# Will this change to a Trainium2 kernel pass its check?

The kernel runs 3 model parts in a row (fnetl, yuan, dsdec) on the 8 cores of one Trainium2 chip. It is written with Tile and Bass and kept as a source tree under src/, which a build step joins into one file. The check builds it, runs it in the instruction-level simulator with the race detector on, and compares the outputs with a reference. The source before the change passes.

## The change

~~~diff
--- a/src/common/plan.py
+++ b/src/common/plan.py
@@ -86,7 +86,8 @@
     "V": ("D", 3840, (128, 3, 256), bf),
     "P": ("D", 5376, (128, 2, 3, 320), bf),
     "QK": ("D", 9216, (128, 4, 320), bf),
-    "AB": ("D", 11776, (128, 2, 2, 320), bf),
+    "AB0": ("D", 11776, (128, 2, 2, 320), bf),
+    "AB1": ("W6", 0, (128, 2, 2, 320), bf),
     "MIX": ("D", 14336, (128, 2, 320), bf),
     "X2": ("W1", 0, (128, 16, 40), f32),
     "GT": ("W2", 0, (128, 2, 2, 320), bf),
--- a/src/yuan/attend.py
+++ b/src/yuan/attend.py
@@ -81,15 +81,13 @@
         p.raw(j)
     s.ends(pe, *a.get("GZ", "WK", "WQ"))
     p.scale_tables()
-    p.product(0)
-    p.product(1)
+    for j in range(4):
+        p.product(j)
     p.turn(0)
     p.turn(1)
     p.turn_leaves(0, act)
     p.turn_leaves(1, act)
     p.rates(4)
-    p.product(2)
-    p.product(3)
     p.turn(2)
     p.turn_leaves(2, act)
     dve.hold(nc.tensor, p.by_block)
--- a/src/yuan/project.py
+++ b/src/yuan/project.py
@@ -30,10 +30,8 @@
     def product(self, j):
         kit, nc, a = self.kit, self.kit.nc, self.kit.arena
         kit.pe.hold(nc.vector, self.full[j])
-        if j >= 2:
-            kit.pe.hold(nc.vector, self.turns[j - 2])
         for c in range(2):
-            ins = nc.vector.tensor_tensor(a["AB"][:, j % 2, c, :], a.bank(RAW[j], T), a["CRS"][:, c, :], MULT)
+            ins = nc.vector.tensor_tensor(a[f"AB{j // 2}"][:, j % 2, c, :], a.bank(RAW[j], T), a["CRS"][:, c, :], MULT)
         self.products.append(kit.dve.tick(ins))
     def rates(self, bank):
         kit, nc = self.kit, self.kit.nc
@@ -49,7 +47,7 @@
             line, count = self.turned[j - 2]
             line.hold(nc.tensor, count)
         kit.dve.hold(nc.tensor, self.products[j])
-        out, ab = a.bank(TURNED[j], T), a["AB"][:, j % 2]
+        out, ab = a.bank(TURNED[j], T), a[f"AB{j // 2}"][:, j % 2]
         nc.tensor.matmul(out, a["CB"][:, :128], ab[:, 0, :], start=True, stop=False)
         ins = nc.tensor.matmul(out, a["CB"][:, TURN_Y : TURN_Y + 128], ab[:, 1, :], start=False, stop=True)
         self.turns.append(kit.pe.tick(ins))
--- a/src/yuan/stage_attention.py
+++ b/src/yuan/stage_attention.py
@@ -17,8 +17,8 @@
         act.hold(nc.tensor, mixed)
         evacuate.by_receiver(kit, s, KD, attend.OUTPUT, product, per_part=8, tokens=ROWS)
         s.last()
-        s.ends(pe, *a.get("AB", "QK", "V", "P", "PTT", "MIX", "WO", "CB", "RATEZ", "IDF"))
+        s.ends(pe, *a.get("AB0", "AB1", "QK", "V", "P", "PTT", "MIX", "WO", "CB", "RATEZ", "IDF"))
         s.ends(act, *a.get("QK", "V", "P", "PTT", "MIX", "STAT"))
-        s.ends(dve, *a.get("AB", "COS2", "SIN2", "RATEZ", "CRS", "QK", "V", "P", "PTT", "STAT"))
+        s.ends(dve, *a.get("AB0", "AB1", "COS2", "SIN2", "RATEZ", "CRS", "QK", "V", "P", "PTT", "STAT"))
         s.ends_all(pe, act, dve)
 
~~~

## Review

The change splits tile AB into AB0 in region D and AB1 in region W6 at offset 0, and moves product(2) and product(3) ahead of turn(0). Which other tiles does src/common/plan.py place in W6 and D, and how are places turned into memory?

~~~text
$ cat -n src/common/plan.py | sed -n '80,150p'
80	    "LNZ": ("K", 4960, (128, 80), f32),
81	    "RATEZ": ("W9", 0, (128, 8, 40), f32),
82	    "CRS": ("W1", 0, (128, 2, 320), f32),
83	    "GZ": ("C", 2560, (128, 8, 320), bf),
84	    "GZC": ("C", 7680, (128, 8, 320), bf),
85	    "PTT": ("D", 0, (128, 2, 3, 320), bf),
86	    "V": ("D", 3840, (128, 3, 256), bf),
87	    "P": ("D", 5376, (128, 2, 3, 320), bf),
88	    "QK": ("D", 9216, (128, 4, 320), bf),
89	    "AB": ("D", 11776, (128, 2, 2, 320), bf),
90	    "MIX": ("D", 14336, (128, 2, 320), bf),
91	    "X2": ("W1", 0, (128, 16, 40), f32),
92	    "GT": ("W2", 0, (128, 2, 2, 320), bf),
93	    "RATE": ("W7", 0, (128, 8, 40), f32),
94	    "SQ2": ("W2", 2560, (128, 16, 40), bf),
95	    "H2T0": ("W2", 3840, (128, 8, 40), bf),
96	    "H2T1": ("W2", 4480, (128, 8, 40), bf),
97	    "HID": ("W6", 0, (128, 6, 320), bf),
98	    "SG": ("W9", 0, (128, 2, 320), bf),
99	    "Y1T": ("W8", 0, (128, 8, 40, 2), bf),
100	    "Y1G": ("B", 0, (80, 8, 1024), bf),
101	    "Y1R": ("W11", 0, (80, 1024), bf),
102	    "XM": ("W11", 0, (128, 16, 24), bf),
103	    "P240": ("W7", 0, (128, 8, 24), bf),
104	    "P241": ("W7", 384, (128, 8, 24), bf),
105	    "WG3": ("A", 0, (128, 16, 684), bf),
106	    "WU3": ("A", 21888, (128, 16, 684), bf),
107	    "LATT0": ("B", 0, (128, 4, 1024), bf),
108	    "LATT1": ("B", 8192, (128, 4, 1024), bf),
109	    "LATT2": ("B", 16384, (128, 4, 1024), bf),
110	    "ROTT0": ("B", 24576, (128, 1024), bf),
111	    "ROTT1": ("B", 26624, (128, 1024), bf),
112	    "ROTT2": ("B", 28672, (128, 1024), bf),
113	    "WQ3": ("D", 0, (128, 16, 384), bf),
114	    "WKV": ("D", 12288, (128, 16, 72), bf),
115	    "LAT0": ("F", 0, (128, 8, 512), bf),
116	    "LAT1": ("F", 8192, (128, 8, 512), bf),
117	    "LAT2": ("F", 16384, (128, 8, 512), bf),
118	    "ROT0": ("F", 24576, (128, 8, 64), bf),
119	    "ROT1": ("F", 25600, (128, 8, 64), bf),
120	    "ROT2": ("F", 26624, (128, 8, 64), bf),
121	    "WUK": ("H", 0, (128, 4, 256), bf),
122	    "WUV": ("H", 2048, (128, 4, 256), bf),
123	    "WUKT": ("B", 30720, (128, 2, 512), bf),
124	    "WO3": ("H", 4096, (128, 2, 2048), bf),
125	    "GX0": ("W2", 0, (128, 8, 192), bf),
126	    "GX1": ("W2", 3072, (128, 8, 192), bf),
127	    "X3T": ("W12", 0, (128, 16, 24), bf),
128	    "GO0": ("OUT", 0, (128, 8, 192), bf),
129	    "GO1": ("OUT", 3072, (128, 8, 192), bf),
130	    "SQQ": ("W9", 0, (128, 16, 24), bf),
131	    "HQ0": ("W9", 768, (128, 8, 24), bf),
132	    "HQ1": ("W9", 1152, (128, 8, 24), bf),
133	    "X4": ("W1", 0, (128, 16, 24), f32),
134	    "DR": ("W2", 0, (128, 576), f32),
135	    "SQ3": ("W2", 2560, (128, 16, 24), bf),
136	    "H3T": ("W2", 3840, (128, 16, 24), bf),
137	    "PR": ("W6", 0, (128, 1040), bf),
138	    "PRT": ("W6", 2080, (128, 9, 96), bf),
139	    "CTX": ("W6", 3808, (128, 512), bf),
140	    "OS0": ("W7", 0, (128, 8, 24), bf),
141	    "OS1": ("W7", 384, (128, 8, 24), bf),
142	    "Y2T": ("W8", 0, (128, 8, 24, 2), bf),
143	    "SG3": ("W9", 0, (128, 6, 24), bf),
144	    "GT3": ("W2", 0, (128, 2, 6, 24), f32),
145	    "FR0": ("F", 0, (128, 8, 192), bf),
146	    "FR1": ("F", 3072, (128, 8, 192), bf),
147	    "FS0": ("W9", 576, (128, 8, 24), bf),
148	    "FS1": ("W9", 960, (128, 8, 24), bf),
149	    "HID3": ("W9", 1344, (128, 6, 24), bf),
150	    "Y2R0": ("W11", 0, (48, 512), bf),
~~~

HID lies in W6 at 0, and PR, PRT and CTX also lie in W6. Lines 81 to 150 do not show how places become memory. How does the attention phase order raw scores, products, turns and leaves in src/yuan/attend.py?

~~~text
$ cat -n src/yuan/attend.py | sed -n '1,80p'
1	from concourse import mybir
2	from src.common.constants import CAUSAL
3	from src.yuan.config import T, TT
4	from src.yuan.project import Projection, keys, queries
5	ACTF, ALU, AX = mybir.ActivationFunctionType, mybir.AluOpType, mybir.AxisListType
6	SCORES = ((0, 1, 2), (3, 5, 6))
7	TURNED, MIXED = (0, 2), (1, 3)
8	OUTPUT = (4, 7, 0, 5, 6, 1, 2, 3)
9	AHEAD = 6
10	STARTS = (0, 320, 520)
11	class Head:
12	    def __init__(self, kit, head):
13	        self.kit, self.head = kit, head
14	        stat = kit.arena["STAT"][:, 16 + 16 * head : 32 + 16 * head]
15	        self.low, self.total, self.rate = (stat[:, 3 * j : 3 * j + 3] for j in range(3))
16	        self.scored, self.found, self.raised, self.scaled = [], [], [], []
17	    def weights(self, i):
18	        first, rows = TT[i]
19	        return self.kit.arena["P"][:rows, self.head, i, : first + rows]
20	    def score(self):
21	        kit, nc, a = self.kit, self.kit.nc, self.kit.arena
22	        k, q, ident = keys(kit, self.head), queries(kit, self.head), a["CB"]
23	        for i, (first, rows) in enumerate(TT):
24	            s = a.bank(SCORES[self.head][i], first + rows, rows=rows)
25	            nc.tensor.matmul(s, q[:, first : first + rows], k[:, : first + rows], start=True, stop=False)
26	            causal = ident[:rows, CAUSAL : CAUSAL + rows]
27	            ins = nc.tensor.matmul(s[:, first : first + rows], ident[:rows, :rows], causal, start=False, stop=True)
28	            self.scored.append(kit.pe.tick(ins))
29	    def maxima(self):
30	        kit, nc = self.kit, self.kit.nc
31	        for i, (first, rows) in enumerate(TT):
32	            kit.pe.hold(nc.vector, self.scored[i])
33	            s = kit.arena.bank(SCORES[self.head][i], first + rows, rows=rows)
34	            self.found.append(kit.dve.tick(nc.vector.tensor_reduce(self.low[:rows, i : i + 1], s, AX.X, ALU.max, negate=True)))
35	    def exponentials(self):
36	        kit, nc = self.kit, self.kit.nc
37	        for i, (first, rows) in enumerate(TT):
38	            kit.dve.hold(nc.scalar, self.found[i])
39	            s = kit.arena.bank(SCORES[self.head][i], first + rows, rows=rows)
40	            ins = nc.scalar.activation(
41	                self.weights(i), s, ACTF.Exp, bias=self.low[:rows, i : i + 1], accum_out=self.total[:rows, i : i + 1]
42	            )
43	            self.raised.append(kit.act.tick(ins))
44	    def normalise(self):
45	        kit, nc = self.kit, self.kit.nc
46	        for i, (_, rows) in enumerate(TT):
47	            kit.act.hold(nc.vector, self.raised[i])
48	            kit.dve.tick(nc.vector.reciprocal(self.rate[:rows, i : i + 1], self.total[:rows, i : i + 1]))
49	        for i, (_, rows) in enumerate(TT):
50	            kit.dve.hold(nc.vector, kit.dve.n - 2 + i if i == 0 else kit.dve.n)
51	            w = self.weights(i)
52	            self.scaled.append(kit.dve.tick(nc.vector.tensor_scalar_mul(w, w, self.rate[:rows, i : i + 1])))
53	    def turn(self):
54	        kit, nc, a = self.kit, self.kit.nc, self.kit.arena
55	        flat = a.bank(TURNED[self.head], 600, dtype=mybir.dt.bfloat16)
56	        for i, (first, rows) in enumerate(TT):
57	            kit.dve.hold(nc.tensor, self.scaled[i])
58	            for j in range(i + 1):
59	                at, cols = STARTS[j] + first - TT[j][0], TT[j][1]
60	                block = a["P"][:rows, self.head, i, TT[j][0] : TT[j][0] + cols]
61	                ins = nc.tensor.transpose(flat[:cols, at : at + rows], block, a["CB"][:rows, :rows])
62	        return kit.pe.tick(ins)
63	    def turned_leave(self, full, line, engine):
64	        kit, a = self.kit, self.kit.arena
65	        copy = kit.nc.scalar.copy if line is kit.act else kit.nc.vector.tensor_copy
66	        flat = a.bank(TURNED[self.head], 600, dtype=mybir.dt.bfloat16)
67	        kit.pe.hold(engine, full)
68	        for j, (first, rows) in enumerate(TT):
69	            ins = copy(a["PTT"][:rows, self.head, j, : T - first], flat[:rows, STARTS[j] : STARTS[j] + T - first])
70	        return line.tick(ins)
71	    def mix(self):
72	        a, out = self.kit.arena, self.kit.arena.bank(MIXED[self.head], T)
73	        for j, (first, rows) in enumerate(TT):
74	            v = a["V"][:rows, j, 128 * self.head : 128 * self.head + 128]
75	            ins = self.kit.nc.tensor.matmul(out[:, first:], v, a["PTT"][:rows, self.head, j, : T - first], start=j == 0, stop=j == 2)
76	        return self.kit.pe.tick(ins)
77	def run(kit, s, output):
78	    nc, a, pe, act, dve = kit.nc, kit.arena, kit.pe, kit.act, kit.dve
79	    p, heads = Projection(kit, s), [Head(kit, 0), Head(kit, 1)]
80	    for j in range(4):
~~~

What waits and banks do raw, product, turn, turn_leaves and rates use in src/yuan/project.py?

~~~text
$ cat -n src/yuan/project.py | sed -n '1,80p'
1	from concourse import mybir
2	from src.common.constants import TURN_Y
3	from src.yuan.config import KZ, SCALE, T, TT
4	MULT = mybir.AluOpType.mult
5	ORDER = (("WK", 0), ("WQ", 0), ("WK", 1), ("WQ", 1))
6	RAW, TURNED = (0, 1, 2, 3), (6, 7, 6, 7)
7	VALUES = ((4, 0), (4, 256), (7, 0))
8	class Projection:
9	    def __init__(self, kit, s):
10	        self.kit, a = kit, kit.arena
11	        self.z = a["GZ"][:].rearrange("p r (k t) -> p r k t", k=KZ)
12	        self.full, self.products, self.turns, self.turned, self.values_full, self.values_out = [], [], [], [], [], []
13	        by_block = a["GZC"][:].rearrange("p k (r t) -> p k r t", r=8)
14	        self.by_block = kit.dve.tick(kit.nc.vector.tensor_copy(by_block, self.z.rearrange("p r k t -> p k r t")))
15	        s.ends(kit.dve, *a.get("GZ", "GZC"))
16	        self.rate = a["RATEZ"][:].rearrange("p r t -> p (r t)")
17	        self.column = a["STAT"][:, 56:59]
18	    def raw(self, j):
19	        name, head = ORDER[j]
20	        out = self.kit.arena.bank(RAW[j], T)
21	        for k in range(KZ):
22	            w = self.kit.arena[name][:, k, 128 * head : 128 * head + 128]
23	            ins = self.kit.nc.tensor.matmul(out, w, self.z[:, :, k, :], start=k == 0, stop=k == KZ - 1)
24	        self.full.append(self.kit.pe.tick(ins))
25	    def scale_tables(self):
26	        for c, table in enumerate(self.kit.arena.get("COS2", "SIN2")):
27	            ins = self.kit.nc.vector.tensor_tensor(self.kit.arena["CRS"][:, c, :], table[:], self.rate, MULT)
28	        self.kit.dve.tick(ins)
29	        self.kit.dve.chain()
30	    def product(self, j):
31	        kit, nc, a = self.kit, self.kit.nc, self.kit.arena
32	        kit.pe.hold(nc.vector, self.full[j])
33	        if j >= 2:
34	            kit.pe.hold(nc.vector, self.turns[j - 2])
35	        for c in range(2):
36	            ins = nc.vector.tensor_tensor(a["AB"][:, j % 2, c, :], a.bank(RAW[j], T), a["CRS"][:, c, :], MULT)
37	        self.products.append(kit.dve.tick(ins))
38	    def rates(self, bank):
39	        kit, nc = self.kit, self.kit.nc
40	        out = kit.arena.bank(bank, len(TT))
41	        for i, (first, count) in enumerate(TT):
42	            ins = nc.tensor.matmul(out[:count, i : i + 1], self.rate[:1, first : first + count], kit.arena["IDF"][:1, :1], start=True, stop=True)
43	        kit.pe.hold(nc.scalar, kit.pe.tick(ins))
44	        nc.scalar.copy(self.column[:120, 0:2], out[:120, 0:2])
45	        self.rates_out = kit.act.tick(nc.scalar.copy(self.column[:80, 2:3], out[:80, 2:3]))
46	    def turn(self, j):
47	        kit, nc, a = self.kit, self.kit.nc, self.kit.arena
48	        if j >= 2:
49	            line, count = self.turned[j - 2]
50	            line.hold(nc.tensor, count)
51	        kit.dve.hold(nc.tensor, self.products[j])
52	        out, ab = a.bank(TURNED[j], T), a["AB"][:, j % 2]
53	        nc.tensor.matmul(out, a["CB"][:, :128], ab[:, 0, :], start=True, stop=False)
54	        ins = nc.tensor.matmul(out, a["CB"][:, TURN_Y : TURN_Y + 128], ab[:, 1, :], start=False, stop=True)
55	        self.turns.append(kit.pe.tick(ins))
56	    def turn_leaves(self, j, line):
57	        kit, nc = self.kit, self.kit.nc
58	        out, scale = kit.arena.bank(TURNED[j], T), SCALE if ORDER[j][0] == "WQ" else 1.0
59	        kit.pe.hold(line.engine, self.turns[j])
60	        scaled = nc.scalar.mul if line is kit.act else nc.vector.tensor_scalar_mul
61	        self.turned.append((line, line.tick(scaled(kit.arena["QK"][:, j, :], out, scale))))
62	    def values(self, i):
63	        kit, (first, count), (bank, at) = self.kit, TT[i], VALUES[i]
64	        out = kit.arena.bank(bank, 256, rows=count, at=at)
65	        for k in range(KZ):
66	            z = kit.arena["GZC"][:, k, first : first + count]
67	            ins = kit.nc.tensor.matmul(out, z, kit.arena["WV"][:, k, :], start=k == 0, stop=k == KZ - 1)
68	        self.values_full.append(kit.pe.tick(ins))
69	    def values_leave(self, i, line):
70	        kit, nc, count, (bank, at) = self.kit, self.kit.nc, TT[i][1], VALUES[i]
71	        kit.pe.hold(line.engine, self.values_full[i])
72	        kit.act.hold(line.engine, self.rates_out)
73	        scaled = nc.scalar.mul if line is kit.act else nc.vector.tensor_scalar_mul
74	        ins = scaled(kit.arena["V"][:count, i, :], kit.arena.bank(bank, 256, rows=count, at=at), self.column[:count, i : i + 1])
75	        self.values_out.append((line, line.tick(ins)))
76	def keys(kit, head):
77	    return kit.arena["QK"][:, ORDER.index(("WK", head)), :]
78	def queries(kit, head):
79	    return kit.arena["QK"][:, ORDER.index(("WQ", head)), :]
~~~

Lines 30 to 37 of project.py show that the wait on turns[j - 2] guarded the reuse of AB by products 2 and 3; turn(j) waits for products[j] at line 51. In which order does run() issue products, turns, values and scores, and which holds does it place?

~~~text
$ cat -n src/yuan/attend.py | sed -n '77,150p'
77	def run(kit, s, output):
78	    nc, a, pe, act, dve = kit.nc, kit.arena, kit.pe, kit.act, kit.dve
79	    p, heads = Projection(kit, s), [Head(kit, 0), Head(kit, 1)]
80	    for j in range(4):
81	        p.raw(j)
82	    s.ends(pe, *a.get("GZ", "WK", "WQ"))
83	    p.scale_tables()
84	    p.product(0)
85	    p.product(1)
86	    p.turn(0)
87	    p.turn(1)
88	    p.turn_leaves(0, act)
89	    p.turn_leaves(1, act)
90	    p.rates(4)
91	    p.product(2)
92	    p.product(3)
93	    p.turn(2)
94	    p.turn_leaves(2, act)
95	    dve.hold(nc.tensor, p.by_block)
96	    act.hold(nc.tensor, p.rates_out)
97	    p.values(0)
98	    p.values_leave(0, act)
99	    act.hold(nc.tensor, p.turned[1][1])
100	    dve.hold(nc.tensor, p.products[2])
101	    heads[0].score()
102	    heads[0].maxima()
103	    p.turn(3)
104	    p.turn_leaves(3, dve)
105	    heads[0].exponentials()
106	    act.hold(nc.tensor, p.values_out[0][1])
107	    p.values(1)
108	    p.values_leave(1, act)
109	    act.hold(nc.tensor, p.turned[2][1])
110	    dve.hold(nc.tensor, p.turned[3][1])
111	    heads[1].score()
112	    heads[1].maxima()
113	    heads[1].exponentials()
114	    p.values(2)
115	    s.ends(pe, *a.get("GZC", "WV"))
116	    heads[0].normalise()
117	    p.values_leave(2, dve)
118	    act.hold(nc.tensor, heads[0].raised[0])
119	    full = heads[0].turn()
120	    turned = heads[0].turned_leave(full, act, nc.scalar)
121	    heads[1].normalise()
122	    for line, count in p.values_out:
123	        line.hold(nc.tensor, count)
124	    act.hold(nc.tensor, turned)
125	    mixed = heads[0].mix()
126	    full = heads[1].turn()
127	    turned = heads[1].turned_leave(full, dve, nc.vector)
128	    pe.hold(nc.scalar, mixed)
129	    act.hold(nc.tensor, act.tick(nc.scalar.copy(a["MIX"][:, 0, :], a.bank(MIXED[0], T))))
130	    for m in range(AHEAD // 2):
131	        output(0, m)
132	    dve.hold(nc.tensor, turned)
133	    pe.hold(nc.scalar, heads[1].mix())
134	    for m in range(AHEAD // 2, AHEAD):
135	        output(0, m)
136	    return act.tick(nc.scalar.copy(a["MIX"][:, 1, :], a.bank(MIXED[1], T)))
~~~

Lines 80 to 134 show no DVE instruction between products 1 and 2, so the DVE issue order is unchanged and the dropped wait on turns remains to be weighed. Where over the whole of src/ are AB, and the W6 tiles HID, PR, PRT and CTX, named, and where is any region or the place table used?

~~~text
$ grep -rnE '"AB"|"AB|"HID"|"PR"|"PRT"|"CTX"|"W6"|PLACES|REGIONS' src
src/schedule.py:75:    send(*(scatter_rows(a["CTX"][32 * b : 32 * b + 16, :], a["GC"][8 * b : 8 * b + 8]) for b in range(3)))
src/common/arena.py:2:from src.common.plan import PLACES, REGIONS
src/common/arena.py:8:        total = sum(REGIONS.values())
src/common/arena.py:12:        for name, size in REGIONS.items():
src/common/arena.py:21:            region, offset, shape, dtype = PLACES[name]
src/common/arena.py:25:            assert offset + size <= REGIONS[region], (name, offset + size, REGIONS[region])
src/common/plan.py:3:REGIONS = {
src/common/plan.py:15:    "W6": 4864,
src/common/plan.py:23:PLACES = {
src/common/plan.py:89:    "AB": ("D", 11776, (128, 2, 2, 320), bf),
src/common/plan.py:97:    "HID": ("W6", 0, (128, 6, 320), bf),
src/common/plan.py:137:    "PR": ("W6", 0, (128, 1040), bf),
src/common/plan.py:138:    "PRT": ("W6", 2080, (128, 9, 96), bf),
src/common/plan.py:139:    "CTX": ("W6", 3808, (128, 512), bf),
src/dsdec/stage_attend.py:55:        ins = nc.scalar.activation(a["PR"][:ROWS, cols], bank, ACTF.Exp, bias=low, accum_out=total[:, i : i + 1])
src/dsdec/stage_attend.py:61:    fresh = dve.tick(nc.vector.tensor_scalar_mul(a["PD"][:ROWS, :], a["CB"][:ROWS, BLOCKS : BLOCKS + 3], a["PR"][:ROWS, 1024:1025]))
src/dsdec/stage_attend.py:65:    ident, prt = a["CB"], a["PRT"]
src/dsdec/stage_attend.py:72:            ins = nc.tensor.transpose(turned[:, ROWS * t : ROWS * t + ROWS], a["PR"][:ROWS, at : at + 128], ident[:ROWS, :ROWS])
src/dsdec/stage_attend.py:111:        act.tick(nc.scalar.mul(a["CTX"][:ROWS, :], a.bank(6, 512, rows=ROWS), rate))
src/dsdec/stage_attend.py:112:        s.ends(act, a["CTX"])
src/dsdec/stage_attend.py:115:        s.ends(pe, *a.get("QP", "GQ", "CB", "LNB", "M3", "KT", "LNT", "PR", "PD", "PRT", "LAT0", "LAT1", "LAT2"))
src/dsdec/stage_attend.py:116:        s.ends(act, *a.get("QP", "DR", "STAT", "EPS", "PR", "PRT"))
src/dsdec/stage_attend.py:117:        s.ends(dve, *a.get("QP", "KT", "LNB", "GCR", "LNT", "STAT", "PR", "PD", "PRT", "CB"))
src/yuan/project.py:36:            ins = nc.vector.tensor_tensor(a["AB"][:, j % 2, c, :], a.bank(RAW[j], T), a["CRS"][:, c, :], MULT)
src/yuan/project.py:52:        out, ab = a.bank(TURNED[j], T), a["AB"][:, j % 2]
src/yuan/stage_ffn.py:57:                nc.vector.tensor_tensor(a["HID"][64 : 64 + count, m, :], gated, scaled[:, 1, :], MULT)
src/yuan/stage_ffn.py:58:            made.append(dve.tick(nc.vector.tensor_tensor(a["HID"][:count, m, :], gated, scaled[:, 1, :], MULT)))
src/yuan/stage_ffn.py:69:                    nc.tensor.matmul(out, a["WDN"][:, k, cols(m)], a["HID"][:, k, :], start=k == 0, stop=False)
src/yuan/stage_ffn.py:73:                nc.tensor.matmul(out, a["WDN"][half, len(FT) - 1, cols(m)], a["HID"][half, len(FT) - 1, :], start=False, stop=True)
src/yuan/stage_ffn.py:86:        s.ends(pe, *a.get("HID", "WDN"))
src/yuan/stage_ffn.py:88:        s.ends(dve, *a.get("SG", "HID", "XM"))
src/yuan/stage_attention.py:20:        s.ends(pe, *a.get("AB", "QK", "V", "P", "PTT", "MIX", "WO", "CB", "RATEZ", "IDF"))
src/yuan/stage_attention.py:22:        s.ends(dve, *a.get("AB", "COS2", "SIN2", "RATEZ", "CRS", "QK", "V", "P", "PTT", "STAT"))
~~~

Outside AB, HID is written at stage_ffn.py lines 57 and 58, and the PR, PRT and CTX uses are in src/dsdec/stage_attend.py and schedule.py line 75. How does src/common/arena.py allocate regions, allow overlaps and interpret names?

~~~text
$ cat -n src/common/arena.py | sed -n '1,70p'
1	from concourse import mybir
2	from src.common.plan import PLACES, REGIONS
3	BANK = 512
4	SIZE = {mybir.dt.bfloat16: 2, mybir.dt.float32: 4}
5	class Arena:
6	    def __init__(self, nc):
7	        self.nc, self.placed = nc, {}
8	        total = sum(REGIONS.values())
9	        nc.alloc_sbuf_tensor("arena", [128, total], mybir.dt.uint8, align_bytes=64)
10	        base = nc.sbuf_base - total
11	        self.start = {}
12	        for name, size in REGIONS.items():
13	            self.start[name] = base
14	            base += size
15	        self.touched = set()
16	        self.used = set()
17	        self.banks = [nc.alloc_psum_tensor(f"bank{i}", [128, BANK], mybir.dt.float32) for i in range(8)]
18	    def __getitem__(self, name):
19	        self.used.add(name)
20	        if name not in self.placed:
21	            region, offset, shape, dtype = PLACES[name]
22	            size = SIZE[dtype]
23	            for n in shape[1:]:
24	                size *= n
25	            assert offset + size <= REGIONS[region], (name, offset + size, REGIONS[region])
26	            self.placed[name] = self.nc.alloc_sbuf_tensor_at(name, list(shape), dtype, offset=self.start[region] + offset)
27	        return self.placed[name]
28	    def get(self, *names):
29	        return [self[name] for name in names]
30	    def bank(self, i, cols, *, rows=128, at=0, dtype=mybir.dt.float32):
31	        self.touched.add(i)
32	        whole = self.banks[i][:]
33	        return (whole if dtype == mybir.dt.float32 else whole.bitcast(dtype))[:rows, at : at + cols]
~~~

arena.py lines 18 to 27 place a tile at region start plus offset with only a size assertion, so line 25 admits 2560 bytes of AB1 in 4864. Who reads arena.used and arena.touched, and where are hold, tick, ends, ends_all and last defined?

~~~text
$ grep -rnE '\.used|\.touched|def (hold|tick|chain|ends|ends_all|last|section|after|begins|free|wait|get)\b|class ' src
src/common/section.py:1:class Section:
src/common/section.py:8:        self.kit.arena.touched.clear()
src/common/section.py:9:        self.kit.arena.used.clear()
src/common/section.py:13:    def ends(self, line, *tensors):
src/common/section.py:15:    def ends_all(self, *lines):
src/common/section.py:17:            self.ends(line, *(self.kit.arena.banks[i] for i in sorted(self.kit.arena.touched)))
src/common/section.py:20:    def last(self):
src/common/section.py:29:        missing = {name for name in self.kit.arena.used if self.kit.arena.placed[name].name not in listed}
src/common/kit.py:6:class Kit:
src/common/kit.py:18:    def section(self, name):
src/common/arena.py:5:class Arena:
src/common/arena.py:15:        self.touched = set()
src/common/arena.py:16:        self.used = set()
src/common/arena.py:19:        self.used.add(name)
src/common/arena.py:28:    def get(self, *names):
src/common/arena.py:31:        self.touched.add(i)
src/common/lines.py:1:class Line:
src/common/lines.py:6:    def tick(self, instruction):
src/common/lines.py:10:    def hold(self, engine, count=None):
src/common/lines.py:12:    def chain(self):
src/common/stream.py:7:class Stream:
src/common/stream.py:54:    def hold(self, engine, *keys):
src/common/exchange.py:7:class Part(NamedTuple):
src/common/exchange.py:23:class Exchange:
src/build.py:43:class Module:
src/build.py:112:            self.edit(n.lineno, line.index(n.name.encode(), line.index(b"class " if isinstance(n, ast.ClassDef) else b"def ", n.col_offset) + 4), n.name, self.prefix + n.name)
src/dsdec/stage_queries.py:8:class Queries:
src/yuan/project.py:8:class Projection:
src/yuan/prepare.py:6:class FoldHalves:
src/yuan/attend.py:11:class Head:
~~~

The results point to src/common/section.py lines 1 to 29 as reader of arena.used and touched, with hold and tick in src/common/lines.py. What does a section record at its end, and does it make any engine wait at entry?

~~~text
$ cat -n src/common/section.py | sed -n '1,60p'
1	class Section:
2	    def __init__(self, kit, name):
3	        self.kit, self.done = kit, {}
4	        self.guard = kit.tc.tile_critical(name=name, done=self.done)
5	    def __enter__(self):
6	        for line in self.kit.lines:
7	            line.n = 0
8	        self.kit.arena.touched.clear()
9	        self.kit.arena.used.clear()
10	        self.kit.stream.enter(self)
11	        self.guard.__enter__()
12	        return self
13	    def ends(self, line, *tensors):
14	        self.at(line.sem, line.n, tensors)
15	    def ends_all(self, *lines):
16	        for line in lines:
17	            self.ends(line, *(self.kit.arena.banks[i] for i in sorted(self.kit.arena.touched)))
18	    def at(self, sem, value, tensors):
19	        self.done.setdefault((sem, value), []).extend(t[:] for t in tensors)
20	    def last(self):
21	        for line in self.kit.lines:
22	            if line.n:
23	                line.chain()
24	                line.tick(line.engine.nop())
25	                self.at(line.sem, line.n, ())
26	    def __exit__(self, *exc):
27	        self.kit.stream.close()
28	        listed = {t.name for tensors in self.done.values() for t in tensors}
29	        missing = {name for name in self.kit.arena.used if self.kit.arena.placed[name].name not in listed}
30	        assert exc[0] or not missing, f"done= leaves out {sorted(missing)}: the section would drain"
31	        for line in self.kit.lines:
32	            assert exc[0] or not line.n or (line.sem, line.n) in self.done, "last() is missing"
33	        return self.guard.__exit__(*exc)
~~~

section.py lines 13 to 33 record semaphore values per tensor in done and assert that each used name is listed; lines 6 and 7 reset line.n at entry, and section.py itself places no wait there. In what order does src/schedule.py run the stages around yuan_attention and its W6 neighbours?

~~~text
$ cat -n src/schedule.py | sed -n '1,80p'
1	from concourse import mybir
2	from src.common.exchange import gather, scatter, scatter_rows, scatter_tokens, to_root
3	from src.common.kit import Kit
4	from src.dsdec import config as dsdec_config
5	from src.dsdec import loads as dsdec_loads
6	from src.dsdec import stage_attend, stage_cache, stage_out, stage_queries
7	from src.dsdec import stage_ffn as dsdec_ffn
8	from src.dsdec import stage_finish as dsdec_finish
9	from src.fnetl import config as fnetl_config
10	from src.fnetl import loads as fnetl_loads
11	from src.fnetl import stage_ffn, stage_norm, stage_rows
12	from src.yuan import config as yuan_config
13	from src.yuan import loads as yuan_loads
14	from src.yuan import prepare, stage_attention, stage_finish
15	from src.yuan import stage_ffn as yuan_ffn
16	from src.yuan import stage_norm as yuan_norm
17	def spec():
18	    return {**fnetl_config.SPEC, **yuan_config.SPEC, **dsdec_config.SPEC}
19	def flat(t):
20	    return t[:].rearrange("p m t -> p (m t)")
21	def run(tc, ins, outs):
22	    kit = Kit(tc, ins, outs)
23	    kit.stream.plan(
24	        fnetl_loads.plan(kit), yuan_loads.plan(kit), dsdec_loads.sequence(kit, 1), dsdec_loads.sequence(kit, 0),
25	        yuan_loads.gate_up(kit, 0)[2:], yuan_loads.gate_up(kit, 1), yuan_loads.down(kit), dsdec_loads.sequence(kit, 2),
26	        dsdec_loads.plan(kit),
27	    )
28	    fnetl(kit)
29	    yuan(kit)
30	    dsdec(kit)
31	    assert not kit.stream.pending, kit.stream.pending[0].key
32	def halves(kit, name):
33	    return (gather(flat(kit.arena[f"{name}{part}"]), kit.arena[f"IN{part}"][:]) for part in range(2))
34	def scatter_parts(kit):
35	    return (scatter(kit.arena[f"OUT{part}"][:], kit.arena[f"SUM{part}"][:]) for part in range(2))
36	def store(kit, engine, out, rows):
37	    for _ in kit.exchange.on_root([engine.engine]):
38	        engine.dma_start(out, rows)
39	def fnetl(kit):
40	    a, exchange = kit.arena, kit.exchange
41	    stage_rows.run(kit)
42	    exchange.send(*halves(kit, "X1B"))
43	    stage_ffn.run(kit)
44	    with exchange.over(*a.get("SUM0", "SUM1", "GZ", "RATEZ")):
45	        exchange.send(*scatter_parts(kit))
46	        prepare.turn_angles(kit, (4, 5))
47	        stage_norm.run(kit)
48	        exchange.send(gather(flat(a["ZR"]), a["GZ"][:]), gather(a["LNZ"][:, 40:80], a["RATEZ"][:]))
49	def yuan(kit):
50	    a, exchange, send = kit.arena, kit.exchange, kit.exchange.send
51	    with exchange.over(*a.get("SUM0", "SUM1", "IN0", "IN1", "RATE")):
52	        stage_attention.run(kit)
53	        send(*scatter_parts(kit))
54	        stage_cache.turn(kit, 1)
55	        yuan_norm.run(kit)
56	        exchange.start(*halves(kit, "H2T"), gather(a["LNR"][:, 80:120], a["RATE"][:]))
57	        stage_cache.turn(kit, 0)
58	        exchange.arrive(1, block=True)
59	        yuan_ffn.first(kit)
60	        exchange.arrive()
61	    send(to_root(a["Y0R"][:80, :], a["Y0G"][:], lambda r: a["Y0G"][:, r, :]))
62	    store(kit, kit.nc.gpsimd, kit.outs[0][:, :].rearrange("(r p) f -> p r f", r=8), a["Y0G"][:])
63	    yuan_ffn.run(kit)
64	    last_rows = [gather(flat(a[f"P24{part}"]), a[f"GX{part}"][:]) for part in range(2)]
65	    rows = [scatter(a[f"OUT{part}"][:], a[f"IN{part}"][:]) for part in range(2)]
66	    send(*(x for pair in zip(last_rows, rows) for x in pair))
67	def dsdec(kit):
68	    nc, a, send = kit.nc, kit.arena, kit.exchange.send
69	    stage_cache.run(kit)
70	    stage_queries.first(kit)
71	    stage_queries.run(kit)
72	    send(scatter_tokens(a["QS"][:], a["GQ"][:]))
73	    stage_attend.run(kit)
74	    kit.tc.no_sync_barrier()
75	    send(*(scatter_rows(a["CTX"][32 * b : 32 * b + 16, :], a["GC"][8 * b : 8 * b + 8]) for b in range(3)))
76	    stage_out.run(kit)
77	    rows = to_root(a["Y1R"][:], a["Y1G"][:], lambda r: a["Y1G"][:, r, :])
78	    sums = [to_root(flat(a[f"FS{h}"]), a[f"FR{h}"][:], lambda r, h=h: a[f"FR{h}"][:, r, :], own=False) for h in range(2)]
79	    products = [gather(flat(a[f"OS{h}"]), a[f"GO{h}"][:]) for h in range(2)]
80	    with kit.exchange.over(*a.get("GO0", "GO1", "Y1G"), *(part.dst for part in sums)):
~~~

schedule.py lines 41 to 63 run fnetl, then stage_attention, stage_cache.turn, yuan_norm and yuan_ffn, so HID comes after AB1 in source order. Which pages in docs describe tile_critical, its done values and how raw tensors at shared addresses are ordered?

~~~text
$ grep -rnE 'tile_critical|done=|alloc_sbuf_tensor_at' docs
(library or docs, not printed)
~~~

The search pointed to docs/trainium-docs/programming-models/02-tile.md lines 118 to 160, on section bodies, done values and aliases. What does that page say an engine waits for on entry, and which accesses to aliases are left unordered, so that AB1 before HID can be decided?

~~~text
$ cat -n docs/trainium-docs/programming-models/02-tile.md | sed -n '116,172p'
(library or docs, not printed)
~~~

For sections with done, the page counts tensors as aliases when alloc_sbuf_tensor_at put them on common bytes with differing name arguments. Tile then keeps accesses to them in order outside section bodies and at their edges; the kernel has to list true values in done and to order the instructions of a body itself. What result does the check give for the changed kernel?

## Verdict

1. The change puts products 2 and 3 into AB1 at W6, issues them before turn(0), and drops the DVE wait on turns[j - 2]. That wait guarded AB's reused halves; each product now has its own half, so no overwrite remains.
2. Read after write: project.py line 51 still holds PE on products[j], and j // 2 with j % 2 selects the written half.
3. PSUM: product(j) waits for full[j]. Scores overwrite banks 0 to 2 after products[2] (attend.py line 100), and bank 3 after turned[3] on DVE (line 110), issued after product 3. Banks 6 and 7 keep project.py lines 48 to 50.
4. Counts and deadlock: DVE issued nothing between products 1 and 2, so its tick order is unchanged. All raw matmuls precede turn(0) on PE, so products wait on no later PE work.
5. Heaviest risk, memory: AB1 takes 2 * 2 * 320 * 2 = 2560 of 4864 bytes and shares W6 with HID, PR and PRT. HID is written in yuan_ffn, PR and PRT in dsdec's stage_attend, all after attention. Tile orders such aliases at section edges, and the changed ends list AB0 and AB1 on pe and dve after last(), satisfying section.py line 30. AB0 keeps AB's bytes in D.

Forecast: passes.

## The check

~~~text
tile_stack_fnetl_yuan_dsdec.py: 39 modules, 1973 lines
Relative error of output 0 in the simulator: 2.732e-03
Relative error of output 1 in the simulator: 6.046e-03
Relative error of output 2 in the simulator: 7.238e-03
1 passed
~~~

## What the pass rests on

The check printed 1 passed, with relative errors of 2.732e-03, 6.046e-03 and 7.238e-03, so the forecast of a pass held. Does the check fail, and by which message, once AB1 is placed back on the bytes of AB0 at D 11776 while the dropped wait stays dropped?

Placing AB1 on bytes apart from AB0 is what stands in for the dropped DVE wait on turns[j - 2]. With AB1 at D 11776, product(2) writes the bytes that turn(0) reads, and product(3) those of turn(1). DVE then waits for full[2] and full[3], both ticked on PE ahead of turn(0), so nothing orders the DVE writes behind the PE reads; aliases are not ordered inside a section body. The race detector should report a RaceCondition between tensor_tensor on DVE and a matmul on PE.

~~~diff
--- a/src/common/plan.py
+++ b/src/common/plan.py
@@ -87,7 +87,7 @@
     "P": ("D", 5376, (128, 2, 3, 320), bf),
     "QK": ("D", 9216, (128, 4, 320), bf),
     "AB0": ("D", 11776, (128, 2, 2, 320), bf),
-    "AB1": ("W6", 0, (128, 2, 2, 320), bf),
+    "AB1": ("D", 11776, (128, 2, 2, 320), bf),
     "MIX": ("D", 14336, (128, 2, 320), bf),
     "X2": ("W1", 0, (128, 16, 40), f32),
     "GT": ("W2", 0, (128, 2, 2, 320), bf),
~~~

Data race: the build is accepted, and the race detector likely stops the run with a RaceCondition between a DVE product written through AB1 and a PE turn reading the same bytes through AB0.

~~~text
tile_stack_fnetl_yuan_dsdec.py: 39 modules, 1973 lines
E   concourse.bass_interp.WorkerRaceCondition: Worker process crashed during simulation: 1 (exit code 1), 2 (exit code 1), 3 (exit code 1), 4 (exit code 1), 5 (exit code 1), 6 (exit code 1), 7 (exit code 1), 8 (exit code 1)
E   Worker 1 raised bass_rust.RaceCondition: Single-core race (core 0)
E   WRITE(timed_kernel/AB1_1213) without proper synchronization with prior op WRITE(timed_kernel/AB0_1206) which is DVE instruction #69, but this WRITE is only synchronized with DVE instructions through #68.
E   Prior Instruction I-1207 : DVE TensorTensor wait:S[line_pe]>=43 out=[dt.bfloat16@timed_kernel/AB0_1206_set:[[1280, 128], [1, 320]]] in=[dt.float32@bank0_set:[[512, 128], [1, 320]], dt.float32@timed_kernel/CRS_1201_set:[[640, 128], [1, 320]]] op=AluOpType.mult  layer=timed_kernel
E   Current Instruction I-1214 : DVE TensorTensor wait:S[line_pe]>=46 out=[dt.bfloat16@timed_kernel/AB1_1213_set:[[1280, 128], [1, 320]]] in=[dt.float32@bank2_set:[[512, 128], [1, 320]], dt.float32@timed_kernel/CRS_1201_set:[[640, 128], [1, 320]]] op=AluOpType.mult  layer=timed_kernel
E   Prior WRITE AP: PhysicalAccessPattern(ap=[[1280, 128], [1, 320]], offset=0, dtype=dt.bfloat16, dynamic_ap_info=None, memref='timed_kernel/AB0_1206', memsetref='timed_kernel/AB0_1206_set', shape_register=None, bass_ap=None)
E   Current WRITE AP: PhysicalAccessPattern(ap=[[1280, 128], [1, 320]], offset=0, dtype=dt.bfloat16, dynamic_ap_info=None, memref='timed_kernel/AB1_1213', memsetref='timed_kernel/AB1_1213_set', shape_register=None, bass_ap=None)
E   Shadow view of prior WRITE:710
E   Shadow view of current WRITE:710
E   Prior Instruction Traceback:
E     File "test_sim_stack_fnetl_yuan_dsdec.py", line 1161, in test_tile_stack_fnetl_yuan_dsdec
E       _rtest()
E     File "test_sim_stack_fnetl_yuan_dsdec.py", line 867, in test_tile_stack_fnetl_yuan_dsdec
E       _ret = tile_stack_fnetl_yuan_dsdec_kernel(tc, ins, outs)
E     File "src/main.py:5, in tile_stack_fnetl_yuan_dsdec_kernel
E       schedule__run(tc, ins, outs)
E     File "src/schedule.py:29, in schedule__run
E       schedule__yuan(kit)
E     File "src/schedule.py:52, in schedule__yuan
E       yuan_stage_attention__run(kit)
E     File "src/yuan/stage_attention.py:16, in yuan_stage_attention__run
E       mixed = yuan_attend__run(kit, s, output)
E     File "src/yuan/attend.py:85, in yuan_attend__run
E       p.product(j)
E     File "src/yuan/project.py:34, in product
E       ins = nc.vector.tensor_tensor(a[f"AB{j // 2}"][:, j % 2, c, :], a.bank(yuan_project__RAW[j], yuan_config__T), a["CRS"][:, c, :], yuan_project__MULT)
E   Current Instruction Traceback:
E     File "test_sim_stack_fnetl_yuan_dsdec.py", line 1161, in test_tile_stack_fnetl_yuan_dsdec
E       _rtest()
E     File "test_sim_stack_fnetl_yuan_dsdec.py", line 867, in test_tile_stack_fnetl_yuan_dsdec
E       _ret = tile_stack_fnetl_yuan_dsdec_kernel(tc, ins, outs)
E     File "src/main.py:5, in tile_stack_fnetl_yuan_dsdec_kernel
E       schedule__run(tc, ins, outs)
E     File "src/schedule.py:29, in schedule__run
E       schedule__yuan(kit)
E     File "src/schedule.py:52, in schedule__yuan
E       yuan_stage_attention__run(kit)
E     File "src/yuan/stage_attention.py:16, in yuan_stage_attention__run
E       mixed = yuan_attend__run(kit, s, output)
E     File "src/yuan/attend.py:85, in yuan_attend__run
...
E     File "src/yuan/project.py:34, in product
E       ins = nc.vector.tensor_tensor(a[f"AB{j // 2}"][:, j % 2, c, :], a.bank(yuan_project__RAW[j], yuan_config__T), a["CRS"][:, c, :], yuan_project__MULT)
E   caused by RuntimeError: in instruction I-1214: OpDebugInfo(OpDebugInfoData { op_name: None, tensorizer_id: None, filename: Some("tile_stack_fnetl_yuan_dsdec.py"), lineno: Some(1519), bass_funcname: Some("yuan_project__Projection.product"), kernel_name: Some("test_tile_stack_fnetl_yuan_dsdec:timed_kernel"), 
E   (The other workers' errors are in this exception's `raised`, and on stderr.)
1 failed
~~~

## Why

The changed kernel passes with products 2 and 3 in AB1 at W6, off AB0's bytes in D, without the DVE wait on turns[j - 2] in src/yuan/project.py; turn(j) still holds PE on products[j]. With AB1 at D 11776 and that wait still absent, the run ended in a RaceCondition. The runs isolate neither a race with turn(0)'s PE reads nor the order between AB1 and the later W6 tile HID.

The try's forecast named the wrong pair: the message reports two DVE writes, product 0 through AB0 and product 2 through AB1. The old wait on turns[0] also ordered those writes, since turn(0) holds PE on products[0].

Here, reusing product bytes held behind the wait on turns[j - 2], separate bytes held without it, and shared bytes without it failed.

Read before the verdict: src/common/plan.py:80-150, src/yuan/attend.py:1-80, src/yuan/project.py:1-80, src/yuan/attend.py:77-150, src/common/arena.py:1-70, src/common/section.py:1-60, src/schedule.py:1-80, docs/trainium-docs/programming-models/02-tile.md:116-172.
